# Will this change to a Trainium2 kernel pass its check?

The kernel runs 3 model parts in a row (swinl, vae, smol135) on the 8 cores of one Trainium2 chip. It is written with Tile and Bass and kept as a source tree under src/, which a build step joins into one file. The check builds it, runs it in the instruction-level simulator with the race detector on, and compares the outputs with a reference. The source before the change passes.

## The change

~~~diff
--- a/src/common/stream.py
+++ b/src/common/stream.py
@@ -1,6 +1,9 @@
-RING = 10
+RING = 4
 def rings(m):
     return [[m.tc.alloc_semaphore(f"stream{r}{k}") for k in range(RING)] for r in "ab"]
+def cut(t, view, src, pieces):
+    n = view.shape[1] // pieces
+    return [(t, view[:, n * k : n * k + n], src[:, n * k : n * k + n]) for k in range(pieces)]
 def send(m, ring, loads, first=0, small=(), sem=None):
     q, each = m.nc.sync, -(-len(small) // max(len(loads), 1))
     for n, (_, out, src) in enumerate(loads):
@@ -10,8 +13,9 @@
         q.dma_start(out=out, in_=src).then_inc(ring[i % RING], 16)
         for _, out, src in small[each * n : each * n + each]:
             q.dma_start(out=out, in_=src).then_inc(sem, 16)
-def landed(engine, ring, i):
-    engine.wait_ge(ring[i % RING], 16 * (i // RING + 1))
+def landed(engine, ring, *loads):
+    for i in loads:
+        engine.wait_ge(ring[i % RING], 16 * (i // RING + 1))
 def finished(ring, loads):
     done = {}
     for i, (t, _, _) in enumerate(loads):
--- a/src/smol135/attn.py
+++ b/src/smol135/attn.py
@@ -1,6 +1,7 @@
 from src.common.api import ALU, COPY, EXP, X, XY, ds
+from src.common import stream
 from src.common.order import whole
-from src.smol135 import rms
+from src.smol135 import plan, rms
 from src.smol135.config import BLOCKS, FEATS, HEADS, PAIRS
 COLS = 6
 QK, V_ = ((1, 0, 384), (2, 384, 768)), (3, 768, 960)
@@ -100,12 +101,15 @@
         if t % 6 == 0:
             P.wait_ge(l.act, act + 1 + t // 6)
         if t == BLOCKS:
-            P.wait_ge(l.dve, dve + 1)
+            P.wait_ge(l.dve, dve + 2)
             P.matmul(m.bank[4][:, 32:50], lhsT=m.c.ones32[:], rhs=d.es[:], start=True, stop=True).then_inc(l.pe, 1)
         for j in range(PAIRS):
             lhs = d.vn[:, j, t, :] if t < BLOCKS else d.vnew[:, j % 3, :, :].rearrange("p c i -> p (c i)")
             i = P.matmul(m.bank[3][:, COLS * j : COLS * j + COLS], lhsT=lhs, rhs=d.e[:, t, COLS * j : COLS * j + COLS], start=t + j == 0, stop=t == BLOCKS, skip_group_check=True)
     i.then_inc(l.pe, 1)
+    stream.landed(V, m.rings[1], *plan.WO)
+    V.tensor_copy(d.wo[64:128, :, :], d.wo[0:64, :, :]).then_inc(l.dve, 1)
+    dve += 1
     V.wait_ge(l.act, act + 2)
     V.tensor_reduce(out=d.es[:], in_=d.e[:].rearrange("p t (j c) -> p j t c", c=2), axis=XY, op=ALU.add).then_inc(l.dve, 1)
     V.wait_ge(l.pe, pe + 1)
@@ -132,6 +136,9 @@
     d, l = m.d, m.lanes[2]
     done = {}
     with m.tc.tile_critical(name="decode_attn", done=done):
+        loads = plan.weights(m, 1)
+        m.nc.sync.wait_ge(l.dve, 1)
+        stream.send(m, m.rings[1], loads)
         tokens(m, l)
         as4 = lambda t: t.rearrange("p (r f b) -> p r f b", r=1, b=2)
         rms.run(m, l, 0, d.x[:].unsqueeze(1), "smol135_g_a", as4(d.h[:, 0:10]), pe=0, act=0, dve=2)
@@ -141,8 +148,9 @@
         scores(m, l, pe=6, dve=17)
         softmax(m, l, pe=8, act=3, dve=21)
         mix(m, l, pe=10, act=3, dve=26)
-        out(m, l, pe=12, dve=31)
+        out(m, l, pe=12, dve=32)
+        done |= stream.finished(m.rings[1], loads)
         done[l.act, 5] = whole([d.r, m.c.eps, m.bank[0], d.raw, d.sc, d.e, m.bank[1], m.bank[2]])
-        done[l.dve, 32] = whole([d.every, d.x, d.sq, d.t, d.r, d.h, m.c.vec[1], d.raw, d.swap, d.vnew, d.qa, d.rt, d.qr, d.kr, d.sc, m.c.newmask, d.nx, d.mx, d.m18, d.dg, d.mb, m.c.tab32, d.e, d.es, d.rec, d.rs2, m.c.sel, d.un, d.mix, d.x1, *m.bank])
+        done[l.dve, 33] = whole([d.wo, d.every, d.x, d.sq, d.t, d.r, d.h, m.c.vec[1], d.raw, d.swap, d.vnew, d.qa, d.rt, d.qr, d.kr, d.sc, m.c.newmask, d.nx, d.mx, d.m18, d.dg, d.mb, m.c.tab32, d.e, d.es, d.rec, d.rs2, m.c.sel, d.un, d.mix, d.x1, *m.bank])
         done[l.pe, 13] = whole([m.c.ones, m.c.ones32, d.sq, d.h, d.w3, d.raw, d.swap, m.c.tab16, d.kr, d.qr, d.kt, d.mx, m.c.tab32, d.dg, d.es, d.vn, d.vnew, d.e, d.wo, d.mix, *m.bank])
 
--- a/src/smol135/plan.py
+++ b/src/smol135/plan.py
@@ -1,6 +1,7 @@
-def cache(m, n):
+def cache(m, n, b):
     t, src = (m.d.kn if n == "k" else m.d.vn), m.ins[f"smol135_{n}_past"]
-    return [(t, t[:, 3 * b : 3 * b + 3].rearrange("p h t d -> p h (t d)"), src[b, :, :, :].rearrange("h (p t) d -> p h (t d)", p=128)) for b in range(2)]
+    return [(t, t[:, 3 * b + h].rearrange("p t d -> p (t d)"), src[b, h, :, :].rearrange("(p t) d -> p (t d)", p=128)) for h in range(3)]
+WO = (4,)
 def weights(m, part):
     d, i, out = m.d, m.ins, []
     first = ((d.w3, d.w3[:, :, 0:576], "w_q"), (d.w3, d.w3[:, :, 576:768], "w_k"), (d.w3, d.w3[:, :, 768:960], "w_v"))
--- a/src/swinl/attn.py
+++ b/src/swinl/attn.py
@@ -11,7 +11,7 @@
         P.wait_ge(l.pool, at.pool + p + 1)
         P.wait_ge(l.act, at.act + ACT[f"k{g}"])
         if p % 2 == 0:
-            landed(P, m.rings[0], plan.BIAS0 if g == 0 else plan.BV + g)
+            landed(P, m.rings[0], *plan.BIAS[g])
     if u >= 4:
         P.wait_ge(l.act, at.act + ACT[f"X{u - 4}"])
     ps = unit(m, u)
--- a/src/swinl/back.py
+++ b/src/swinl/back.py
@@ -1,6 +1,5 @@
 from src.common import consts, stream
 from src.common.order import whole
-from src.smol135 import plan as decode_plan
 from src.swinl import ln2, mlp, oproj, out, plan
 from src.vae import plan as vae_plan
 def run(m):
@@ -13,7 +12,7 @@
         oproj.own_half(m, l)
         oproj.run(m, l, pe=1, dve=2)
         m.nc.sync.wait_ge(l.pe, 5)
-        loads = plan.rest(m) + vae_plan.weights(m) + decode_plan.cache(m, "k") + decode_plan.cache(m, "v")
+        loads = plan.rest(m) + vae_plan.weights(m)
         stream.send(m, m.rings[1], loads)
         ln2.run(m, l, pe=1, act=0, dve=2)
         mlp.run(m, l, pe=7, act=7, dve=15)
--- a/src/swinl/front.py
+++ b/src/swinl/front.py
@@ -32,7 +32,7 @@
         ln1.run(m, l, pe=0, act=0, dve=3)
         nc.scalar.preload_act_table_set("natural_log_exp_and_others")
         at = Lanes(pe=7, act=6, dve=20, pool=2)
-        nc.vector.wait_ge(m.rings[0][plan.TABLES], 16)
+        stream.landed(nc.vector, m.rings[0], plan.TABLES)
         nc.vector.tensor_copy(c.tab16[:, 128:256], c.tab32[:, 128:256]).then_inc(l.dve, 1)
         at = at._replace(dve=at.dve + 1)
         steps(m, l, at)
--- a/src/swinl/ln1.py
+++ b/src/swinl/ln1.py
@@ -8,7 +8,7 @@
 def run(m, l, pe, act, dve):
     s, V, S, P = m.s, m.nc.vector, m.nc.scalar, m.nc.tensor
     def stats(t, p):
-        landed(V, m.rings[0], plan.X0 + t)
+        landed(V, m.rings[0], plan.X[t])
         parts = [s.x[:p, t, 384 * c : 384 * c + 384] for c in range(2)]
         norms.token_stats(V, l, parts, s.st[:p, t, :, :], s.mv[:p, t, :], dve + BN[t] - 1)
         S.wait_ge(l.dve, dve + BN[t] + 1)
--- a/src/swinl/mlp.py
+++ b/src/swinl/mlp.py
@@ -17,7 +17,7 @@
 def down(m, l, u):
     s, P = m.s, m.nc.tensor
     if u in (12, 18):
-        landed(P, m.rings[1], plan.DOWN2 if u == 12 else plan.DOWN3)
+        landed(P, m.rings[1], *plan.DOWN[u // 6])
     for f in range(6):
         out = m.bank[6 + f // 3][:, 160 * (f % 3) : 160 * (f % 3) + 160]
         i = P.matmul(out, lhsT=s.wdn[u // 6][:, u % 6, 128 * f : 128 * f + 128], rhs=s.hid[:, u, :], start=u == 0 and f % 3 == 0, stop=u == HIDDEN - 1, skip_group_check=True)
@@ -40,8 +40,8 @@
             P.wait_ge(l.dve, dve + 2 * u - 2)
         if u >= 4:
             P.wait_ge(l.act, act + u - 3)
-        if u == 18:
-            landed(P, m.rings[1], plan.UP3)
+        if u in (12, 18):
+            landed(P, m.rings[1], *plan.UP[u // 6])
         ps = m.bank[UP[u % 4]][:, 0:160]
         for k in range(6):
             i = P.matmul(ps, lhsT=s.wup[u // 6][:, k, 128 * (u % 6) : 128 * (u % 6) + 128], rhs=s.h2t[:, k, :], start=k == 0, stop=k == 5)
--- a/src/swinl/plan.py
+++ b/src/swinl/plan.py
@@ -1,28 +1,31 @@
-from src.common.api import dram, ds
+from src.common.api import AP, dram, ds
+from src.common.stream import cut
 from src.swinl.config import OWN, TILES
-X0, EYE, WQ, WK, TABLES, BIAS0, WV, BV = 0, 3, 4, 5, 6, 7, 8, 9
+X, EYE, WQ, WK, TABLES, BIAS, WV, BV = (0, 1, 2), 3, (4, 5), (6, 7), 8, ((9, 10), (14, 15), (16, 17)), (11, 12), 13
 def front(m):
     s, c, i = m.s, m.c, m.ins
-    bias = lambda g: (s.bias[g], s.bias[g][:], dram(i["swinl_pos_bias"], 896 + 4 * g * 2559, [[1, 128], [2559, 4], [1, 576]]))
+    weight = lambda t, n: cut(t, t[:], rows(i["swinl_" + n]), 2)
+    bias = lambda g: cut(s.bias[g], s.bias[g][:], dram(i["swinl_pos_bias"], 896 + 4 * g * 2559, [[1, 128], [2559, 4], [1, 576]]), 2)
     out = [(s.x, s.x[:p, t, :], i["swinl_x"][128 * t : 128 * t + p, :]) for t, p in TILES]
-    out += [(c.tab32, c.tab32[:, 0:128], m.tables[:, 0:128]), (s.wq, s.wq[:], rows(i["swinl_w_q"])), (s.wk, s.wk[:], rows(i["swinl_w_k"]))]
-    out += [(c.tab32, c.tab32[:, 128:384], m.tables[:, 128:384]), bias(0), (s.wv, s.wv[:], rows(i["swinl_w_v"]))]
-    return out + [(s.bv, s.bv[:], dram(i["swinl_b_v"], 0, [[0, 128], [1, 384]])), bias(1), bias(2)]
+    out += [(c.tab32, c.tab32[:, 0:128], m.tables[:, 0:128])] + weight(s.wq, "w_q") + weight(s.wk, "w_k")
+    out += [(c.tab32, c.tab32[:, 128:384], m.tables[:, 128:384])] + bias(0) + weight(s.wv, "w_v")
+    return out + [(s.bv, s.bv[:], dram(i["swinl_b_v"], 0, [[0, 128], [1, 384]]))] + bias(1) + bias(2)
 def back(m, pid):
     s, i, half = m.s, m.ins, pid % 2
-    out = [(s.xo, s.xo[:80, :, :], i["swinl_x"][ds(half * OWN, OWN), :].rearrange("(s p) d -> p s d", p=80))]
+    out = [(s.wo, s.wo[:, 3 * k : 3 * k + 3, :], rows(i["swinl_w_o"][ds(at * 384, 384), :])) for k, at in enumerate((half, 1 - half))]
+    out += [(s.xo, s.xo[:80, :, :], i["swinl_x"][ds(half * OWN, OWN), :].rearrange("(s p) d -> p s d", p=80))]
     out += [(s.bo, s.bo[0:1, :], i["swinl_b_o"][:].rearrange("(o f) -> o f", o=1))]
     out += [(m.c.edge, m.c.edge[:], m.edges[ds(pid * 128, 128), :]), (m.c.sel, m.c.sel[:], m.halves[:, :]), (m.c.newmask, m.c.newmask[:2, :], m.newmask[:, :])]
-    out = [(s.wo, s.wo[:, 3 * k : 3 * k + 3, :], rows(i["swinl_w_o"][ds(at * 384, 384), :])) for k, at in enumerate((half, 1 - half))] + out
-    return out + [up(m, 0), down(m, 0), up(m, 1), down(m, 1), up(m, 2)]
-DOWN2, UP3, DOWN3 = 0, 1, 2
+    return out + up(m, 0) + down(m, 0) + up(m, 1) + down(m, 1)
+UP, DOWN = {2: (0, 1, 2), 3: (6, 7, 8)}, {2: (3, 4, 5), 3: (9, 10, 11)}
 def rest(m):
-    return [down(m, 2), up(m, 3), down(m, 3)]
+    return up(m, 2) + down(m, 2) + up(m, 3) + down(m, 3)
 def up(m, c):
-    return m.s.wup[c], m.s.wup[c][:], rows(m.ins["swinl_w_up"][:, 768 * c : 768 * c + 768])
+    return cut(m.s.wup[c], m.s.wup[c][:], rows(m.ins["swinl_w_up"][:, 768 * c : 768 * c + 768]), 3)
 def down(m, c):
-    return m.s.wdn[c], m.s.wdn[c][:], rows(m.ins["swinl_w_down"][768 * c : 768 * c + 768, :])
+    return cut(m.s.wdn[c], m.s.wdn[c][:], rows(m.ins["swinl_w_down"][768 * c : 768 * c + 768, :]), 3)
 def rows(view):
+    view = view if isinstance(view, AP) else view[:, :]
     return view.rearrange("(f p) c -> p f c", p=128)
 def pieces():
     spans = [[(c, max(160 * c, 96 * r - 2), min(160 * c + 160, 96 * r + 98, 768)) for c in range(8)] for r in range(8)]
--- a/src/swinl/qkv.py
+++ b/src/swinl/qkv.py
@@ -10,7 +10,7 @@
         before = BANK_BEFORE[name]
         P.wait_ge(*((l.act, at.act + ACT[before]) if before in ACT else (l.dve, at.dve + DVE[before])))
     if name in ("Q0", "K0", "V1"):
-        landed(P, ring, {"Q": plan.WQ, "K": plan.WK, "V": plan.WV}[name[0]])
+        landed(P, ring, *{"Q": plan.WQ, "K": plan.WK, "V": plan.WV}[name[0]])
     bank = m.bank[PROJECT_BANK[name]]
     for f in range(FEATS):
         if name == "Q0":
--- a/src/vae/attn.py
+++ b/src/vae/attn.py
@@ -1,8 +1,9 @@
-from src.common import norms, pipes
+from src.common import norms, pipes, stream
 from src.common.api import ALU, BF16, COPY, EXP, IDENT, X
 from src.common.consts import column
 from src.common.order import whole
 from src.smol135 import keys
+from src.smol135 import plan as decode_plan
 from src.vae.blocks import aggregate
 from src.vae.config import N, SCALE, TILES
 def normed(m):
@@ -55,13 +56,13 @@
                 V.tensor_scalar(out=v.q2[:, o, :], in0=ps, scalar1=SCALE, scalar2=None, op0=ALU.mult).then_inc(l.dve, 1)
         V.wait_ge(l.pe, 9)
         V.tensor_scalar(out=v.row[0:1, :], in0=m.bank[1][0:1, 0:N], scalar1=SCALE, scalar2=None, op0=ALU.mult).then_inc(l.dve, 1)
-        P.wait_ge(l.act, 3)
-        for j, banks in ((0, (2, 3)), (1, (4, 5))):
-            keys.flip(m, l, 4 + j, banks, pe=9 + 2 * j, act=4 + j, dve=6 + j)
-        V.tensor_copy(m.d.wo[64:128, :, :], m.d.wo[0:64, :, :]).then_inc(l.dve, 1)
-        done[l.act, 6] = whole([v.qt, v.q2, m.d.kt, m.c.vec[1], *m.bank])
-        done[l.dve, 9] = whole([m.d.wo, v.row, v.one, v.bk, v.qt, v.q2, m.d.kt, m.c.vec[1], *m.bank])
-        done[l.pe, 13] = whole([v.wq, v.wkt, v.h, v.qt, v.bk, m.d.kn, m.c.tab16, *m.bank])
+        P.wait_ge(l.act, 4)
+        P.wait_ge(l.dve, 6)
+        for j, banks in ((0, (2, 3)), (1, (4, 5)), (2, (7, 0))):
+            keys.flip(m, l, 3 + j, banks, pe=9 + 2 * j, act=4 + j, dve=6 + j)
+        done[l.act, 7] = whole([v.qt, v.q2, m.d.kt, m.c.vec[1], *m.bank])
+        done[l.dve, 9] = whole([v.row, v.one, v.bk, v.qt, v.q2, m.d.kt, m.c.vec[1], *m.bank])
+        done[l.pe, 15] = whole([v.wq, v.wkt, v.h, v.qt, v.bk, m.d.kn, m.c.tab16, *m.bank])
 def scores(m, l):
     v, V, S, P = m.v, m.nc.vector, m.nc.scalar, m.nc.tensor
     for c in range(2):
@@ -93,6 +94,9 @@
     v, l, V, S, P = m.v, m.lanes[0], m.nc.vector, m.nc.scalar, m.nc.tensor
     done = {}
     with m.tc.tile_critical(name="vae_attend", done=done):
+        loads = decode_plan.cache(m, "v", 0) + decode_plan.cache(m, "v", 1) + decode_plan.weights(m, 0)
+        m.nc.sync.wait_ge(l.pe, 2)
+        stream.send(m, m.rings[0], loads)
         scores(m, l)
         rows_of_h(m, l, pe=2, act=2, dve=2)
         V.wait_ge(l.act, 2)
@@ -137,6 +141,7 @@
         V.wait_ge(l.dve, 16)
         V.tensor_copy(v.tail[:].rearrange("p (k t) -> p k t", k=4), v.yt[:, :, 80:96]).then_inc(l.dve, 1)
         S.preload_act_table_set("sqrt_and_others")
+        done |= stream.finished(m.rings[0], loads)
         done[l.act, 7] = whole([v.p, v.sm, v.mx, v.hn, v.ph, v.mix, m.c.vec[1], *m.bank])
         done[l.dve, 17] = whole([v.p, v.sm, v.mx, v.hn, v.pt, v.ph, v.mix, v.yt, v.tail, v.xin, m.c.vec[1], *m.bank])
         done[l.pe, 18] = whole([v.row, v.one, v.q2, v.ht, v.p, v.hn, v.pt, v.ph, v.wv, v.mix, v.wo, m.c.tab16, *m.bank])
--- a/src/vae/blocks.py
+++ b/src/vae/blocks.py
@@ -30,7 +30,7 @@
     v, l, V, S, P = m.v, m.lanes[1], m.nc.vector, m.nc.scalar, m.nc.tensor
     done = {}
     with m.tc.tile_critical(name="vae_first", done=done):
-        loads = decode_plan.weights(m, 0)
+        loads = decode_plan.cache(m, "k", 0)
         m.nc.sync.wait_ge(l.dve, 13)
         stream.send(m, m.rings[0], loads)
         fold_keys(m, l)
@@ -55,18 +55,16 @@
             i = V.bn_stats(out=v.st2l[:, 6 * k : 6 * k + 6], in_=m.bank[FIRST[k]][:, 1 : 1 + N])
         i.then_inc(l.dve, 1)
         S.preload_act_table_set("sqrt_and_others")
-        for j, banks in ((0, (5, 6)), (1, (7, 4))):
-            keys.flip(m, l, j, banks, pe=10 + 2 * j, act=4 + j, dve=14 + j)
         done |= stream.finished(m.rings[0], loads)
-        done[l.act, 6] = whole([v.wkt, v.s1, v.sd, v.sc, v.sh, v.xs, m.c.eps, m.d.kt, *m.bank])
+        done[l.act, 4] = whole([v.wkt, v.s1, v.sd, v.sc, v.sh, v.xs, m.c.eps, *m.bank[:5]])
         done[l.dve, 14] = whole([v.st2l])
-        done[l.dve, 16] = whole([v.wkt, v.ct, v.tmp, v.st1, v.mv, v.d, v.sd, v.sc, v.sh, v.s1, m.d.kt, m.c.vec[1], m.c.edge, *m.bank])
-        done[l.pe, 14] = whole([v.wk, v.wc1, v.mv, v.d, v.s1, m.d.kn, m.c.tab16, m.c.tab32, *m.bank])
+        done[l.dve, 14] = done[l.dve, 14] + whole([v.wkt, v.ct, v.tmp, v.st1, v.mv, v.d, v.sd, v.sc, v.sh, v.s1, m.c.vec[1], m.c.edge, *m.bank[:5]])
+        done[l.pe, 10] = whole([v.wk, v.wc1, v.mv, v.d, v.s1, m.c.tab16, m.c.tab32, *m.bank[:5]])
 def second(m):
     v, l, V, S, P = m.v, m.lanes[0], m.nc.vector, m.nc.scalar, m.nc.tensor
     done = {}
     with m.tc.tile_critical(name="vae_second", done=done):
-        loads = decode_plan.weights(m, 1)
+        loads = decode_plan.cache(m, "k", 1)
         m.nc.sync.wait_ge(l.dve, 11)
         stream.send(m, m.rings[1], loads)
         aggregate(m, l, v.st2)
@@ -91,11 +89,13 @@
             stats(k - 1)
         stats(TILES - 1).then_inc(l.dve, 1)
         S.preload_act_table_set("sqrt_and_others")
-        for j, banks in ((0, (0, 1)), (1, (2, 3))):
-            keys.flip(m, l, 2 + j, banks, pe=6 + 2 * j, act=2 + j, dve=16 + j)
+        for j, banks in ((0, (0, 1)), (1, (2, 3)), (2, (5, 6))):
+            if j == 2:
+                P.wait_ge(l.dve, 13)
+            keys.flip(m, l, j, banks, pe=6 + 2 * j, act=2 + j, dve=16 + j)
         done |= stream.finished(m.rings[1], loads)
-        done[l.act, 4] = whole([v.s2, v.sd, v.sc, v.sh, m.c.eps, m.d.kt, *m.bank])
+        done[l.act, 5] = whole([v.s2, v.sd, v.sc, v.sh, m.c.eps, m.d.kt, *m.bank])
         done[l.dve, 16] = whole([v.st3l])
-        done[l.dve, 18] = whole([v.ct, v.st2, v.mv, v.d, v.sd, v.sc, v.sh, v.s2, v.xin, v.xs, m.d.kt, m.c.vec[1], m.c.edge, *m.bank])
-        done[l.pe, 10] = whole([v.wc2, v.mv, v.d, v.s2, m.d.kn, m.c.tab16, m.c.tab32, *m.bank])
+        done[l.dve, 19] = whole([v.ct, v.st2, v.mv, v.d, v.sd, v.sc, v.sh, v.s2, v.xin, v.xs, m.d.kt, m.c.vec[1], m.c.edge, *m.bank])
+        done[l.pe, 12] = whole([v.wc2, v.mv, v.d, v.s2, m.d.kn, m.c.tab16, m.c.tab32, *m.bank])
 
--- a/src/vae/plan.py
+++ b/src/vae/plan.py
@@ -1,7 +1,8 @@
+from src.common.stream import cut
 def weights(m):
     v, i = m.v, m.ins
     rows = lambda n: i["vae_w_" + n][:, :].rearrange("(k p) o -> p k o", p=128)
-    conv = lambda t, n: (t, t[:].rearrange("p j k o -> p (j k) o"), i["vae_w_" + n][:, :, :].rearrange("j (k p) o -> p (j k) o", p=128))
-    out = [conv(v.wc1, "c1"), (v.wk, v.wk[:], rows("k")), conv(v.wc2, "c2")]
+    conv = lambda t, n: cut(t, t[:].rearrange("p j k o -> p (j k) o"), i["vae_w_" + n][:, :, :].rearrange("j (k p) o -> p (j k) o", p=128), 4)
+    out = conv(v.wc1, "c1") + [(v.wk, v.wk[:], rows("k"))] + conv(v.wc2, "c2")
     return out + [(t, t[:], rows(n)) for t, n in ((v.wq, "q"), (v.wv, "v"), (v.wo, "o"))]
 
~~~

## Review

The diff moves decode key flips 0 and 1 from vae_first to vae_second and flip 3 from vae_second to queries in src/vae/attn.py, and loads the cache in these two files. In blocks.py, which waits, semaphore counts and banks surround the moved flips in first and the loads in first and second?

~~~text
$ cat -n src/vae/blocks.py | sed -n '1,80p'
1	from src.common import norms, pipes, stream
2	from src.common.api import ALU, COPY, SILU
3	from src.common.consts import column
4	from src.common.order import whole
5	from src.smol135 import keys
6	from src.smol135 import plan as decode_plan
7	from src.vae.config import HALO, N, TILES, WIDE
8	FIRST, SECOND = (0, 1, 2, 3), (5, 6, 7, 4)
9	def aggregate(m, l, every):
10	    for k in range(TILES):
11	        i = m.nc.vector.bn_aggr(out=m.v.mv[:, k, :], in_=every[:, :, 6 * k : 6 * k + 6])
12	    i.then_inc(l.dve, 1)
13	def edges(m, l, t, n, act):
14	    V, w = m.nc.vector, t.shape[2]
15	    V.wait_ge(l.act, act)
16	    for a, side in ((0, 0), (w - n, 1)):
17	        i = V.tensor_scalar(out=t[:, :, a : a + n], in0=t[:, :, a : a + n], scalar1=m.c.edge[:, side : side + 1], scalar2=None, op0=ALU.mult)
18	    i.then_inc(l.dve, 1)
19	def fold_keys(m, l):
20	    v, V, S = m.v, m.nc.vector, m.nc.scalar
21	    for e in range(4):
22	        ps = pipes.flips(m, l, e, [v.wk[:, c, 128 * e : 128 * e + 128] for c in range(4)])
23	        if e % 2 == 0:
24	            V.wait_ge(l.pe, e + 1)
25	            V.tensor_copy(v.wkt[:, e, :], ps).then_inc(l.dve, 1)
26	        else:
27	            S.wait_ge(l.pe, e + 1)
28	            S.activation(out=v.wkt[:, e, :], in_=ps, func=COPY).then_inc(l.act, 1)
29	def first(m):
30	    v, l, V, S, P = m.v, m.lanes[1], m.nc.vector, m.nc.scalar, m.nc.tensor
31	    done = {}
32	    with m.tc.tile_critical(name="vae_first", done=done):
33	        loads = decode_plan.weights(m, 0)
34	        m.nc.sync.wait_ge(l.dve, 13)
35	        stream.send(m, m.rings[0], loads)
36	        fold_keys(m, l)
37	        V.tensor_tensor(out=v.ct[:], in0=column(m, "vae_b_c1c", n=4), in1=column(m, "vae_time", n=4), op=ALU.add)
38	        V.tensor_copy(v.tmp[:, :, 0:48].rearrange("p k (r s) -> p k r s", r=4), v.st1[:, 0:4, :].rearrange("p r (k s) -> p k r s", k=4))
39	        V.tensor_copy(v.tmp[:, :, 48:54], v.st1[:, 4, :].rearrange("p (k s) -> p k s", k=4)[:, :, 0:6]).then_inc(l.dve, 1)
40	        V.wait_ge(l.dve, 3)
41	        for k in range(TILES):
42	            i = V.bn_aggr(out=v.mv[:, k, :], in_=v.tmp[:, k, :])
43	        i.then_inc(l.dve, 1)
44	        norms.group_scale(m, l, 4, v.mv, "vae_g_r1", "vae_b_r1", None, pe=4, act=2, dve=4)
45	        S.preload_act_table_set("silu_and_others")
46	        S.wait_ge(l.dve, 12)
47	        for k in range(TILES):
48	            i = S.activation(out=v.s1[:, k, :], in_=v.xs[:, :, k], func=SILU, scale=v.sc[:, k : k + 1], bias=v.sh[:, k : k + 1])
49	        i.then_inc(l.act, 1)
50	        edges(m, l, v.s1, 2, act=4)
51	        P.wait_ge(l.dve, 13)
52	        pipes.conv(m, l, FIRST, v.wc1, v.s1, WIDE - 2)
53	        for k in range(TILES):
54	            V.wait_ge(l.pe, 7 + k)
55	            i = V.bn_stats(out=v.st2l[:, 6 * k : 6 * k + 6], in_=m.bank[FIRST[k]][:, 1 : 1 + N])
56	        i.then_inc(l.dve, 1)
57	        S.preload_act_table_set("sqrt_and_others")
58	        for j, banks in ((0, (5, 6)), (1, (7, 4))):
59	            keys.flip(m, l, j, banks, pe=10 + 2 * j, act=4 + j, dve=14 + j)
60	        done |= stream.finished(m.rings[0], loads)
61	        done[l.act, 6] = whole([v.wkt, v.s1, v.sd, v.sc, v.sh, v.xs, m.c.eps, m.d.kt, *m.bank])
62	        done[l.dve, 14] = whole([v.st2l])
63	        done[l.dve, 16] = whole([v.wkt, v.ct, v.tmp, v.st1, v.mv, v.d, v.sd, v.sc, v.sh, v.s1, m.d.kt, m.c.vec[1], m.c.edge, *m.bank])
64	        done[l.pe, 14] = whole([v.wk, v.wc1, v.mv, v.d, v.s1, m.d.kn, m.c.tab16, m.c.tab32, *m.bank])
65	def second(m):
66	    v, l, V, S, P = m.v, m.lanes[0], m.nc.vector, m.nc.scalar, m.nc.tensor
67	    done = {}
68	    with m.tc.tile_critical(name="vae_second", done=done):
69	        loads = decode_plan.weights(m, 1)
70	        m.nc.sync.wait_ge(l.dve, 11)
71	        stream.send(m, m.rings[1], loads)
72	        aggregate(m, l, v.st2)
73	        norms.group_scale(m, l, 4, v.mv, "vae_g_r2", "vae_b_r2", v.ct[:], pe=0, act=0, dve=1)
74	        S.preload_act_table_set("silu_and_others")
75	        S.wait_ge(l.dve, 10)
76	        for k in range(TILES):
77	            i = S.activation(out=v.s2[:, k, :], in_=m.bank[FIRST[k]][:, 0 : WIDE - 2], func=SILU, scale=v.sc[:, k : k + 1], bias=v.sh[:, k : k + 1])
78	        i.then_inc(l.act, 1)
79	        edges(m, l, v.s2, 1, act=2)
80	        P.wait_ge(l.dve, 11)
~~~

In vae_first the old flips used banks 5, 6, 7 and 4; vae_second reads FIRST banks 0 to 3 at line 77, so those must stay occupied by first until then. The open banks are then the question: in the rest of second, which banks does the convolution write, and which counts does each engine reach before the third flip on banks 5 and 6?

~~~text
$ cat -n src/vae/blocks.py | sed -n '80,102p'
80	        P.wait_ge(l.dve, 11)
81	        pipes.conv(m, l, SECOND, v.wc2, v.s2, N)
82	        def residual(k):
83	            V.wait_ge(l.pe, 3 + k)
84	            V.scalar_tensor_tensor(out=v.xin[:, k, :], in0=m.bank[SECOND[k]][:, 0:N], scalar=column(m, "vae_b_c2c", k), in1=v.xs[:, HALO : HALO + N, k], op0=ALU.add, op1=ALU.add).then_inc(l.dve, 1)
85	        def stats(k):
86	            V.wait_ge(l.dve, 12 + k)
87	            return V.bn_stats(out=v.st3l[:, 6 * k : 6 * k + 6], in_=v.xin[:, k, :])
88	        residual(0)
89	        for k in range(1, TILES):
90	            residual(k)
91	            stats(k - 1)
92	        stats(TILES - 1).then_inc(l.dve, 1)
93	        S.preload_act_table_set("sqrt_and_others")
94	        for j, banks in ((0, (0, 1)), (1, (2, 3))):
95	            keys.flip(m, l, 2 + j, banks, pe=6 + 2 * j, act=2 + j, dve=16 + j)
96	        done |= stream.finished(m.rings[1], loads)
97	        done[l.act, 4] = whole([v.s2, v.sd, v.sc, v.sh, m.c.eps, m.d.kt, *m.bank])
98	        done[l.dve, 16] = whole([v.st3l])
99	        done[l.dve, 18] = whole([v.ct, v.st2, v.mv, v.d, v.sd, v.sc, v.sh, v.s2, v.xin, v.xs, m.d.kt, m.c.vec[1], m.c.edge, *m.bank])
100	        done[l.pe, 10] = whole([v.wc2, v.mv, v.d, v.s2, m.d.kn, m.c.tab16, m.c.tab32, *m.bank])
~~~

The diff passes l, a group number, banks and three counts to keys.flip of src/smol135/keys.py, which blocks.py imports at line 5. Which waits does flip place, how many increments does it give, and which cache slices does it read?

~~~text
$ cat -n src/smol135/keys.py | sed -n '1,40p'
1	from src.common import pipes
2	from src.common.api import COPY
3	def flip(m, l, j, banks, pe, act, dve):
4	    d, V, S = m.d, m.nc.vector, m.nc.scalar
5	    for a, b, bank in ((0, 8, banks[0]), (8, 11, banks[1])):
6	        ps = pipes.flips(m, l, bank, [d.kn[:, j, t, :] for t in range(a, b)])
7	        out = d.kt[:, j, a:b, :].rearrange("p t k -> p (t k)")
8	        if a == 0:
9	            V.wait_ge(l.pe, pe + 1)
10	            V.tensor_copy(out, ps).then_inc(l.dve, 1)
11	        else:
12	            S.wait_ge(l.pe, pe + 2)
13	            S.activation(out=out, in_=ps, func=COPY).then_inc(l.act, 1)
~~~

Lines 83 to 88 count one vector increment per residual, each with its own bank of SECOND (5, 6, 7, 4), and line 86 takes 12 for residual 0, so 13 follows the reads of banks 5 and 6; keys.py gives one increment on each of vector and scalar per flip. The diff now puts flips 3 to 5 in src/vae/attn.py on banks 2, 3, 4, 5, 7 and 0. Which readers of those banks are covered by act 4 and dve 6?

~~~text
$ cat -n src/vae/attn.py | sed -n '9,88p'
9	    v, l, V, S = m.v, m.lanes[1], m.nc.vector, m.nc.scalar
10	    done = {}
11	    with m.tc.tile_critical(name="vae_normed", done=done):
12	        aggregate(m, l, v.st3)
13	        norms.group_scale(m, l, 0, v.mv, "vae_g_at", "vae_b_at", None, pe=0, act=0, dve=1)
14	        S.preload_act_table_set("exp_and_others")
15	        V.wait_ge(l.dve, 9)
16	        S.wait_ge(l.dve, 9)
17	        for k in range(TILES):
18	            sc, sh = v.sc[:, k : k + 1], v.sh[:, k : k + 1]
19	            if k < 2:
20	                V.tensor_scalar(out=v.h[:, k, :], in0=v.xin[:, k, :], scalar1=sc, scalar2=sh, op0=ALU.mult, op1=ALU.add).then_inc(l.dve, 1)
21	            else:
22	                S.activation(out=v.h[:, k, :], in_=v.xin[:, k, :], func=IDENT, scale=sc, bias=sh).then_inc(l.act, 1)
23	        done[l.act, 3] = whole([v.h, v.xin, v.sd, v.sc, v.sh, m.c.eps])
24	        done[l.dve, 11] = whole([v.h, v.xin, v.st3, v.mv, v.d, v.sd, v.sc, v.sh, m.c.vec[1], m.bank[0]])
25	        done[l.pe, 2] = whole([v.mv, v.d, m.c.tab32, m.bank[0]])
26	def queries(m):
27	    v, l, V, S, P = m.v, m.lanes[2], m.nc.vector, m.nc.scalar, m.nc.tensor
28	    done = {}
29	    with m.tc.tile_critical(name="vae_queries", done=done):
30	        V.memset(v.row[:], 0.0)
31	        V.memset(v.one[:], 1.0)
32	        V.tensor_copy(v.bk[:], column(m, "vae_b_k", n=4)).then_inc(l.dve, 1)
33	        pipes.dense(m, l, (1, 2, 3, 4), v.wq, v.h, N)
34	        for o in range(TILES):
35	            ps, b = m.bank[1 + o][:, 0:N], column(m, "vae_b_q", o)
36	            if o % 2 == 0:
37	                S.wait_ge(l.pe, o + 1)
38	                S.activation(out=v.qt[:, o, :], in_=ps, func=IDENT, bias=b).then_inc(l.act, 1)
39	            else:
40	                V.wait_ge(l.pe, o + 1)
41	                V.tensor_scalar(out=v.qt[:, o, :], in0=ps, scalar1=b, scalar2=None, op0=ALU.add).then_inc(l.dve, 1)
42	        P.wait_ge(l.act, 2)
43	        P.wait_ge(l.dve, 3)
44	        pipes.dense(m, l, (5, 6, 7, 0), v.wkt, v.qt, N)
45	        for e in range(TILES):
46	            i = P.matmul(m.bank[1][0:1, 0:N], lhsT=v.bk[:, e : e + 1], rhs=v.qt[:, e, :], start=e == 0, stop=e == TILES - 1)
47	        i.then_inc(l.pe, 1)
48	        for o in range(TILES):
49	            ps = m.bank[(5, 6, 7, 0)[o]][:, 0:N]
50	            if o % 2 == 0:
51	                S.wait_ge(l.pe, 5 + o)
52	                S.activation(out=v.q2[:, o, :], in_=ps, func=COPY, scale=SCALE).then_inc(l.act, 1)
53	            else:
54	                V.wait_ge(l.pe, 5 + o)
55	                V.tensor_scalar(out=v.q2[:, o, :], in0=ps, scalar1=SCALE, scalar2=None, op0=ALU.mult).then_inc(l.dve, 1)
56	        V.wait_ge(l.pe, 9)
57	        V.tensor_scalar(out=v.row[0:1, :], in0=m.bank[1][0:1, 0:N], scalar1=SCALE, scalar2=None, op0=ALU.mult).then_inc(l.dve, 1)
58	        P.wait_ge(l.act, 3)
59	        for j, banks in ((0, (2, 3)), (1, (4, 5))):
60	            keys.flip(m, l, 4 + j, banks, pe=9 + 2 * j, act=4 + j, dve=6 + j)
61	        V.tensor_copy(m.d.wo[64:128, :, :], m.d.wo[0:64, :, :]).then_inc(l.dve, 1)
62	        done[l.act, 6] = whole([v.qt, v.q2, m.d.kt, m.c.vec[1], *m.bank])
63	        done[l.dve, 9] = whole([m.d.wo, v.row, v.one, v.bk, v.qt, v.q2, m.d.kt, m.c.vec[1], *m.bank])
64	        done[l.pe, 13] = whole([v.wq, v.wkt, v.h, v.qt, v.bk, m.d.kn, m.c.tab16, *m.bank])
65	def scores(m, l):
66	    v, V, S, P = m.v, m.nc.vector, m.nc.scalar, m.nc.tensor
67	    for c in range(2):
68	        ps = m.bank[1 + c][:N, 0:384]
69	        P.matmul(ps, lhsT=v.row[:], rhs=v.one[:], start=True, stop=False)
70	        for k in range(TILES):
71	            i = P.matmul(ps, lhsT=v.q2[:, k, :], rhs=v.ht[:, k, 384 * c : 384 * c + 384], start=False, stop=k == TILES - 1)
72	        i.then_inc(l.pe, 1)
73	        V.wait_ge(l.pe, c + 1)
74	        i = V.tensor_reduce(out=v.mx[:N, c : c + 1], in_=ps, axis=X, op=ALU.max, negate=True)
75	    i.then_inc(l.dve, 1)
76	    V.wait_ge(l.dve, 1)
77	    V.tensor_tensor(out=v.mx[:N, 2:3], in0=v.mx[:N, 0:1], in1=v.mx[:N, 1:2], op=ALU.min).then_inc(l.dve, 1)
78	    S.wait_ge(l.dve, 2)
79	    for c in range(2):
80	        S.activation(out=v.p[:N, 384 * c : 384 * c + 384], in_=m.bank[1 + c][:N, 0:384], func=EXP, bias=v.mx[:N, 2:3], accum_out=v.sm[:N, c : c + 1]).then_inc(l.act, 1)
81	def rows_of_h(m, l, pe, act, dve):
82	    v, V, S = m.v, m.nc.vector, m.nc.scalar
83	    for n in range(3):
84	        ps = pipes.flips(m, l, 3 + n, [v.ht[:, k, 128 * t : 128 * t + 128] for t in (2 * n, 2 * n + 1) for k in range(4)])
85	        out = v.hn[:, 2 * n : 2 * n + 2, :].rearrange("p t c -> p (t c)")
86	        if n < 2:
87	            V.wait_ge(l.pe, pe + n + 1)
88	            V.tensor_copy(out, ps).then_inc(l.dve, 1)
~~~

Lines 36 to 57 give act 4 after the reads of banks 5 and 7 and dve 6 after those of banks 6, 0 and 1; that orders flips 3 to 5 in queries. The diff cuts RING from 10 to 4 in stream.py and splits the loads. Does send wait for the previous transfer on a ring semaphore before it issues the next, and what does finished report as done?

~~~text
$ cat -n src/common/stream.py | sed -n '1,40p'
1	RING = 10
2	def rings(m):
3	    return [[m.tc.alloc_semaphore(f"stream{r}{k}") for k in range(RING)] for r in "ab"]
4	def send(m, ring, loads, first=0, small=(), sem=None):
5	    q, each = m.nc.sync, -(-len(small) // max(len(loads), 1))
6	    for n, (_, out, src) in enumerate(loads):
7	        i = first + n
8	        if i >= RING:
9	            q.wait_ge(ring[i % RING], 16 * (i // RING))
10	        q.dma_start(out=out, in_=src).then_inc(ring[i % RING], 16)
11	        for _, out, src in small[each * n : each * n + each]:
12	            q.dma_start(out=out, in_=src).then_inc(sem, 16)
13	def landed(engine, ring, i):
14	    engine.wait_ge(ring[i % RING], 16 * (i // RING + 1))
15	def finished(ring, loads):
16	    done = {}
17	    for i, (t, _, _) in enumerate(loads):
18	        done.setdefault((ring[i % RING], 16 * (i // RING + 1)), []).append(t[:])
19	    return done
~~~

The same diff moves loads of kn, vn, w3, wo and the decode weights to later blocks. Who else calls stream or plan in src/swinl and src/vae?

~~~text
$ grep -rnE 'stream\.|rings|landed|decode_plan|\b(kn|vn|kt|w3|wo)\b|tile_pool|alloc_|\.(first|second|normed|queries|attend)\(|lanes =|semaphore' src
src/swinl/mlp.py:3:from src.common.stream import landed
src/swinl/mlp.py:20:        landed(P, m.rings[1], plan.DOWN2 if u == 12 else plan.DOWN3)
src/swinl/mlp.py:44:            landed(P, m.rings[1], plan.UP3)
src/swinl/front.py:23:        stream.send(m, m.rings[0], first)
src/swinl/front.py:30:        stream.send(m, m.rings[0], second, len(first), late, m.latesem)
src/swinl/front.py:35:        nc.vector.wait_ge(m.rings[0][plan.TABLES], 16)
src/swinl/front.py:41:        done |= stream.finished(m.rings[0], first + second)
src/swinl/front.py:47:        done[l.act, act] = whole([c.vec[0], c.eps, s.mv, s.rs, s.ht, s.kt, s.p, s.mx, s.pt, s.ln, s.rec, *m.bank])
src/swinl/front.py:48:        done[l.pe, pe] = whole([c.tab16, c.ones, s.h, s.ht, s.wq, s.wk, s.wv, *s.bias, s.qz, s.kt, s.v, s.p, s.pt, c.rows[0], *m.bank])
src/swinl/attn.py:2:from src.common.stream import landed
src/swinl/attn.py:14:            landed(P, m.rings[0], plan.BIAS0 if g == 0 else plan.BV + g)
src/swinl/attn.py:22:        i = P.matmul(out, lhsT=s.qz[:, g, h % 4, 128 * t : 128 * t + n], rhs=s.kt[:, g, :], start=False, stop=True)
src/swinl/plan.py:16:    out = [(s.wo, s.wo[:, 3 * k : 3 * k + 3, :], rows(i["swinl_w_o"][ds(at * 384, 384), :])) for k, at in enumerate((half, 1 - half))] + out
src/swinl/back.py:3:from src.smol135 import plan as decode_plan
src/swinl/back.py:16:        loads = plan.rest(m) + vae_plan.weights(m) + decode_plan.cache(m, "k") + decode_plan.cache(m, "v")
src/swinl/back.py:17:        stream.send(m, m.rings[1], loads)
src/swinl/back.py:22:        done |= stream.finished(m.rings[1], loads)
src/swinl/back.py:26:        done[l.pe, 33] = whole([m.c.rows[1], m.c.tab16, m.c.ones, s.xo, s.bo, s.mixo, *s.mixr, s.wo, s.h2, s.h2t, *s.wup, *s.wdn, s.hid, s.x1, *m.bank])
src/swinl/qkv.py:3:from src.common.stream import landed
src/swinl/qkv.py:8:    ring = m.rings[0]
src/swinl/qkv.py:13:        landed(P, ring, {"Q": plan.WQ, "K": plan.WK, "V": plan.WV}[name[0]])
src/swinl/qkv.py:30:        landed(q, m.rings[0], plan.BV)
src/swinl/qkv.py:33:        q.activation(out=s.kt[:, n, :], in_=bank[:, 0:320], func=IDENT, bias=column(m, "swinl_b_k", n)).then_inc(l.act, 1)
src/swinl/ln1.py:4:from src.common.stream import landed
src/swinl/ln1.py:11:        landed(V, m.rings[0], plan.X0 + t)
src/swinl/ln1.py:23:    landed(V, m.rings[0], plan.EYE)
src/swinl/oproj.py:15:            P.matmul(ps, lhsT=s.mixo[:, g, 80 * k : 80 * k + 80], rhs=s.wo[:, g, cols], start=False, stop=False)
src/swinl/oproj.py:18:            i = P.matmul(ps, lhsT=s.mixr[g][:, 80 * k : 80 * k + 80], rhs=s.wo[:, 3 + g, cols], start=False, stop=g == 2)
src/vae/attn.py:61:        V.tensor_copy(m.d.wo[64:128, :, :], m.d.wo[0:64, :, :]).then_inc(l.dve, 1)
src/vae/attn.py:62:        done[l.act, 6] = whole([v.qt, v.q2, m.d.kt, m.c.vec[1], *m.bank])
src/vae/attn.py:63:        done[l.dve, 9] = whole([m.d.wo, v.row, v.one, v.bk, v.qt, v.q2, m.d.kt, m.c.vec[1], *m.bank])
src/vae/attn.py:64:        done[l.pe, 13] = whole([v.wq, v.wkt, v.h, v.qt, v.bk, m.d.kn, m.c.tab16, *m.bank])
src/vae/attn.py:133:        pipes.dense(m, l, (0, 1, 2, 7), v.wo, v.mix, N)
src/vae/attn.py:142:        done[l.pe, 18] = whole([v.row, v.one, v.q2, v.ht, v.p, v.hn, v.pt, v.ph, v.wv, v.mix, v.wo, m.c.tab16, *m.bank])
src/vae/plan.py:6:    return out + [(t, t[:], rows(n)) for t, n in ((v.wq, "q"), (v.wv, "v"), (v.wo, "o"))]
src/vae/blocks.py:6:from src.smol135 import plan as decode_plan
src/vae/blocks.py:33:        loads = decode_plan.weights(m, 0)
src/vae/blocks.py:35:        stream.send(m, m.rings[0], loads)
src/vae/blocks.py:60:        done |= stream.finished(m.rings[0], loads)
src/vae/blocks.py:61:        done[l.act, 6] = whole([v.wkt, v.s1, v.sd, v.sc, v.sh, v.xs, m.c.eps, m.d.kt, *m.bank])
(73 lines in all)
~~~

Lines 8 to 10 of stream.py make the queue wait for the previous transfer on the same semaphore, and finished lists each load under its own count; where tiles and lanes are set stays open. WO = (4,) in the diff relies on the order of weights: which list does part 1 give?

~~~text
$ cat -n src/smol135/plan.py | sed -n '1,30p'
1	def cache(m, n):
2	    t, src = (m.d.kn if n == "k" else m.d.vn), m.ins[f"smol135_{n}_past"]
3	    return [(t, t[:, 3 * b : 3 * b + 3].rearrange("p h t d -> p h (t d)"), src[b, :, :, :].rearrange("h (p t) d -> p h (t d)", p=128)) for b in range(2)]
4	def weights(m, part):
5	    d, i, out = m.d, m.ins, []
6	    first = ((d.w3, d.w3[:, :, 0:576], "w_q"), (d.w3, d.w3[:, :, 576:768], "w_k"), (d.w3, d.w3[:, :, 768:960], "w_v"))
7	    for t, view, n in (first, ((d.wg, d.wg[:], "w_gate"), (d.wu, d.wu[:], "w_up")))[part]:
8	        src = i["smol135_" + n]
9	        out += [(t, view[:, 0:4, :], src[0:512, :].rearrange("(k p) o -> p k o", p=128)), (t, view[0:64, 4, :], src[512:576, :])]
10	    if part:
11	        out += [(d.wo, d.wo[0:64, :, :], i["smol135_w_o"][:, :].rearrange("(h d) o -> d h o", d=64))]
12	        out += [(d.wd, d.wd[:96, :, :], i["smol135_w_down"][:, :].rearrange("(j p) o -> p j o", p=96))]
13	    return out
~~~

The placement matters because the diff delays the loads of kn, vn and the decode weights: at which lines are these tiles given memory, and where are the passes called in order?

~~~text
$ grep -rnE 'tile_pool|\.tile\(|offset|\.(first|second|normed|queries|attend|heads|attention)\(|[^_]alloc_|Lanes\(|def (place|run|tiles|pool)|kn\b.*=|release|, ?(kn|vn|w3)\b' src
src/swinl/ln2.py:4:def run(m, l, pe, act, dve):
src/swinl/mlp.py:33:def run(m, l, pe, act, dve):
src/swinl/front.py:18:def run(m):
src/swinl/front.py:34:        at = Lanes(pe=7, act=6, dve=20, pool=2)
src/swinl/back.py:6:def run(m):
src/swinl/ln1.py:8:def run(m, l, pe, act, dve):
src/swinl/oproj.py:6:def run(m, l, pe, dve):
src/schedule.py:15:def run(tc, ins, outs):
src/schedule.py:32:        vae_blocks.first(m)
src/schedule.py:34:        vae_blocks.second(m)
src/schedule.py:36:        vae_attn.normed(m)
src/schedule.py:38:        vae_attn.queries(m)
src/schedule.py:39:        vae_attn.attend(m)
src/common/arena.py:56:            t = nc.alloc_sbuf_tensor_at(e[0], [128, *e[2:]], e[1], offset=base + at)
src/common/arena.py:65:    m.bank = [nc.alloc_psum_tensor(f"bank{b}", [128, 512], F32) for b in range(8)]
src/common/stream.py:3:    return [[m.tc.alloc_semaphore(f"stream{r}{k}") for k in range(RING)] for r in "ab"]
src/common/order.py:4:    return Lanes(*(m.tc.alloc_semaphore(f"{name}_{e}") for e in Lanes._fields))
src/common/consts.py:12:def place(m):
src/common/consts.py:35:    m.vecsem, m.latesem = m.tc.alloc_semaphore("vectors"), m.tc.alloc_semaphore("late_vectors")
src/common/api.py:13:def dram(t, offset, dims):
src/common/api.py:15:    return bass.AP(a.tensor, a.offset + offset, dims)
src/smol135/attn.py:131:def run(m):
src/smol135/rms.py:4:def run(m, l, bank, x, gain, out, pe, act, dve):
src/smol135/plan.py:2:    t, src = (m.d.kn if n == "k" else m.d.vn), m.ins[f"smol135_{n}_past"]
src/smol135/prep.py:4:def run(m):
src/build.py:89:            self.edits.append((n.lineno, n.col_offset, n.end_col_offset, new))
src/build.py:95:                self.edit(n.lineno, n.col_offset, n.id, new)
src/build.py:103:                        self.edits.append((a.lineno, a.col_offset, a.end_col_offset, f"{a.name} as {self.prefix}{short}"))
src/build.py:105:                        self.edits.append((a.lineno, a.col_offset, a.end_col_offset, f"{a.name}, {short} as {self.prefix}{short}"))
src/build.py:108:            self.edits.append((n.lineno, n.col_offset, n.end_col_offset, "global " + ", ".join(self.prefix + x for x in n.names)))
src/build.py:112:            self.edit(n.lineno, line.index(n.name.encode(), line.index(b"class " if isinstance(n, ast.ClassDef) else b"def ", n.col_offset) + 4), n.name, self.prefix + n.name)
src/build.py:181:    def place(name):
~~~

The list of plan.py puts wo at index 4 after two loads each of wg and wu, so WO = (4,) fits, and wd is index 5. The grep shows tiles put at fixed offsets by arena.py line 56. Which span does each of kn, vn, kt, w3, wg, wu, wo and wd have, and which vision or VAE tiles lie on them?

~~~text
$ cat -n src/common/arena.py | sed -n '1,75p'
1	from types import SimpleNamespace
2	from src.common.api import BF16, F32, U8
3	SBUF_BYTES = 207 * 1024
4	B, F = BF16, F32
5	CONST = [
6	    ("c_tab32", F, 384), ("c_tab16", B, 256), ("c_ones", B, 128), ("c_ones32", F, 128), ("c_eps", F, 2),
7	    ("c_rows0", B, 128), ("c_vec0", F, 18), ("c_rows1", B, 128), ("c_vec1", F, 106), ("c_edge", F, 2), ("c_sel", F, 8), ("c_newmask", F, 36),
8	    ("v_xs", B, 100, 4), ("v_st1", F, 8, 48),
9	]
10	ATT = [
11	    ("s_x", B, 3, 768), ("s_h", B, 3, 768), ("s_ht", B, 6, 320), ("s_wq", B, 6, 384), ("s_wk", B, 6, 384), ("s_wv", B, 6, 384),
12	    ("s_bias0", B, 4, 576), ("s_bias1", B, 4, 576), ("s_bias2", B, 4, 576), ("s_bv", B, 384),
13	    ("s_qt", B, 3, 320), ("s_qz", B, 3, 4, 320), ("s_kt", B, 3, 320), ("s_v", B, 3, 384), ("s_p", B, 15, 384), ("s_mx", F, 32),
14	    ("s_pt", B, 4, 2, 1024), ("s_ln", F, 320), ("s_rec", F, 2, 320), ("s_st", F, 3, 2, 6), ("s_mv", F, 3, 2), ("s_rs", F, 6),
15	]
16	ATT_NEXT = [
17	    ("v_wc1", B, 3, 4, 512), ("v_wk", B, 4, 512), ("v_wkt", B, 4, 512), ("v_wc2", B, 3, 4, 512), ("v_wq", B, 4, 512), ("v_wv", B, 4, 512), ("v_wo", B, 4, 512),
18	    ("d_kn", B, 6, 11, 128), ("d_vn", B, 6, 11, 128),
19	]
20	BACK = [
21	    ("s_mix0", B, 2, 160), ("s_mix1", B, 2, 160), ("s_mix2", B, 2, 160), ("s_mixr0", B, 160), ("s_mixr1", B, 160), ("s_mixr2", B, 160),
22	    ("s_xl", B, 160, 4), ("s_xr", B, 160, 2), ("s_st1", F, 4, 2, 6), ("s_yo", B, 2, 768),
23	    ("s_st2", F, 2, 2, 6), ("s_mv2", F, 2, 2), ("s_rs2", F, 4), ("s_nb2", F, 2),
24	]
25	BACK_LOW = [
26	    ("s_mixo", B, 3, 160), ("s_wo", B, 6, 768), ("s_xo", B, 2, 768), ("s_bo", B, 768), ("s_h2", B, 2, 768), ("s_h2t", B, 6, 160), ("s_x1", B, 2, 2, 768), ("s_hid", B, 24, 160),
27	]
28	BACK_NEXT = [
29	    ("d_raw", B, 896), ("d_swap", B, 896), ("d_vnew", B, 3, 2, 64), ("d_sc", F, 12, 36), ("d_e", B, 12, 36), ("d_qa", F, 3, 18), ("d_qr", B, 2, 9, 2), ("d_kr", B, 3, 2),
30	    ("d_nx", F, 18), ("d_mx", F, 18), ("d_m18", F, 1), ("d_dg", F, 18), ("d_mb", F, 18), ("d_es", F, 18), ("d_rec", F, 18), ("d_rs2", F, 18, 2), ("d_un", F, 18, 2), ("d_mix", B, 2, 9),
31	    ("d_x", F, 5, 2), ("d_sq", B, 80), ("d_r", F, 32), ("d_t", F, 80), ("d_h", B, 80), ("d_every", B, 8, 64), ("d_x1", F, 5, 2), ("d_x1all", F, 8, 10),
32	    ("d_hid", B, 32), ("d_gs", F, 32), ("d_part", F, 80), ("d_parts", F, 8, 80), ("d_tot", F, 80), ("d_y2", B, 80), ("d_yo", B, 640), ("d_rt", F, 2, 2, 2),
33	]
34	MLPW = [(f"s_w{n}{c}", B, 6, 768) for c in range(4) for n in ("up", "dn")]
35	MLPW_NEXT = [
36	    ("d_kt", B, 6, 11, 128), ("d_wo", B, 9, 576), ("d_w3", B, 5, 960), ("d_wg", B, 5, 192), ("d_wu", B, 5, 192), ("d_wd", B, 2, 576),
37	    ("v_tmp", F, 4, 54), ("v_mv", F, 4, 2), ("v_d", F, 4), ("v_sd", F, 4), ("v_sc", F, 4), ("v_sh", F, 4), ("v_ct", F, 4), ("v_xin", F, 4, 96), ("v_s1", B, 4, 100), ("v_s2", B, 4, 98),
38	    ("v_st2l", F, 24), ("v_st2", F, 8, 24), ("v_st3l", F, 24), ("v_st3", F, 8, 24), ("v_h", B, 4, 96), ("v_ht", B, 4, 768), ("v_qt", B, 4, 96), ("v_q2", B, 4, 96),
39	    ("v_row", B, 96), ("v_bk", B, 4), ("v_hn", B, 6, 512), ("v_p", B, 768), ("v_mx", F, 4), ("v_sm", F, 4), ("v_one", B, 384), ("v_pt", B, 6, 96), ("v_ph", B, 4, 96),
40	    ("v_mix", B, 4, 96), ("v_yt", B, 4, 96), ("v_tail", B, 64), ("v_yo", B, 512),
41	]
42	STRETCHES = ((CONST,), (ATT, ATT_NEXT), (BACK + BACK_LOW,), (MLPW, MLPW_NEXT))
43	def size(entry):
44	    n = 4 if entry[1] == F32 else 2
45	    for d in entry[2:]:
46	        n *= d
47	    return -(-n // 32) * 32
48	def draw(m, stack):
49	    nc = m.nc
50	    stack.enter_context(nc.sbuf_tensor("arena", [128, SBUF_BYTES], U8))
51	    base = nc.sbuf_base - SBUF_BYTES
52	    for owner in "csvd":
53	        setattr(m, owner, SimpleNamespace())
54	    def lay(entries, at):
55	        for e in entries:
56	            t = nc.alloc_sbuf_tensor_at(e[0], [128, *e[2:]], e[1], offset=base + at)
57	            setattr(getattr(m, e[0][0]), e[0][2:], t)
58	            at += size(e)
59	        return at
60	    top = 0
61	    for uses in STRETCHES:
62	        low = top + sum(map(size, BACK)) if uses[0][0] is BACK[0] else None
63	        top = max([lay(u, top) for u in uses] + ([lay(BACK_NEXT, low)] if low else []))
64	        assert top <= SBUF_BYTES, (uses[0][0][0], top)
65	    m.bank = [nc.alloc_psum_tensor(f"bank{b}", [128, 512], F32) for b in range(8)]
66	    s = m.s
67	    s.bias, s.mix, s.mixr = ([getattr(s, f"{n}{g}") for g in range(3)] for n in ("bias", "mix", "mixr"))
68	    s.wup, s.wdn = ([getattr(s, f"w{n}{c}") for c in range(4)] for n in ("up", "dn"))
~~~

The same grep shows src/schedule.py calling the blocks in order at lines 32 to 39. What runs between the blocks, in particular where does st2l become st2 and where is the decode prep placed relative to the moved cache loads?

~~~text
$ cat -n src/schedule.py | sed -n '1,55p'
1	from contextlib import ExitStack
2	from concourse import mybir
3	from src.common import arena, consts, exchange, order, stream
4	from src.common.api import BF16, ds
5	from src.smol135 import attn as decode_attn
6	from src.smol135 import mlp as decode_mlp
7	from src.smol135 import prep as decode_prep
8	from src.swinl import back as swinl_back
9	from src.swinl import front as swinl_front
10	from src.swinl import plan as swinl_plan
11	from src.vae import attn as vae_attn
12	from src.vae import blocks as vae_blocks
13	class Machine:
14	    pass
15	def run(tc, ins, outs):
16	    with ExitStack() as stack:
17	        m = Machine()
18	        m.tc, m.nc, m.ins, m.outs = tc, tc.nc, ins, outs
19	        arena.draw(m, stack)
20	        m.lanes = [order.lanes(m, n) for n in "abc"]
21	        m.rings = stream.rings(m)
22	        consts.place(m)
23	        nc, s, v = m.nc, m.s, m.v
24	        m.y0, m.y1 = nc.dram_tensor("y0_all", [1280, 768], BF16), nc.dram_tensor("y1_all", [768, 512], BF16)
25	        nc.gpsimd.memset(v.xs[:], 0.0)
26	        swinl_front.run(m)
27	        exchange.swap(m, s.mixr, s.mix)
28	        swinl_back.run(m)
29	        exchange.scatter(m, v.xs, s.xl, swinl_plan.pieces(), lambda: swinl_back.stats(m), v.st1, s.st1[:].rearrange("p k c s -> p (k c s)"))
30	        swinl_back.rows(m)
31	        decode_prep.run(m)
32	        vae_blocks.first(m)
33	        exchange.gather(m, v.st2, v.st2l[:], "R p f -> S p R f")
34	        vae_blocks.second(m)
35	        exchange.gather(m, v.st3, v.st3l[:], "R p f -> S p R f")
36	        vae_attn.normed(m)
37	        exchange.gather(m, v.ht[:].rearrange("p k (r t) -> p k r t", r=8), v.h[:], "R p k t -> S p k R t")
38	        vae_attn.queries(m)
39	        vae_attn.attend(m)
40	        exchange.gather(m, m.d.every, v.tail[:], "R p f -> S p R f")
41	        vae_attn.rows(m)
42	        exchange.collect(m, m.y0, lambda r: m.y0[160 * r : 160 * r + 160, :].rearrange("(s p) d -> p s d", p=80), s.yo[:80])
43	        exchange.collect(m, m.y1, lambda r: m.y1[96 * r : 96 * r + 96, :], v.yo[:96, :])
44	        store(m, 0, m.y0, s.yo[:80], lambda t: t[0:160, :].rearrange("(s p) d -> p s d", p=80), 160)
45	        store(m, 1, m.y1, v.yo[:96, :], lambda t: t[0:96, :], 96)
46	        decode_attn.run(m)
47	        exchange.gather(m, m.d.x1all, m.d.x1[:].rearrange("p f b -> p (f b)"), "R p f -> S p R f")
48	        decode_mlp.share(m)
49	        exchange.gather(m, m.d.parts, m.d.part[:], "R p f -> S p R f")
50	        decode_mlp.total(m)
51	        nc.sync.dma_start(out=outs[2][:, :], in_=m.d.yo[:16, 0:576])
52	def store(m, n, there, mine, own, first):
53	    for arm in m.tc.SwitchCoreId([mybir.EngineType.SP], n=exchange.ARMS):
54	        if arm.logical % 8 == 0:
55	            m.nc.sync.dma_start(out=own(m.outs[n]), in_=mine)
~~~

The arena lines show that kn and vn share memory only with front tiles of ATT, and kt, wo, w3, wg, wu and wd with the wup and wdn tiles of MLPW; the schedule runs front and back before vae_first, while the contents of decode prep, called at line 31, stay unread. front.py sends two groups on one ring with a split index: do the new indices of the diff still match the split there?

~~~text
$ cat -n src/swinl/front.py | sed -n '14,52p'
14	        else:
15	            (qkv.project if kind in "KQV" else qkv.evacuate)(m, l, name, at)
16	    for p in range(PAIRS):
17	        qkv.spread(m, l, p, at)
18	def run(m):
19	    nc, c, s, l = m.nc, m.c, m.s, m.lanes[0]
20	    done = {}
21	    with m.tc.tile_critical(name="swinl_front", done=done):
22	        first = plan.front(m)
23	        stream.send(m, m.rings[0], first)
24	        m.pid_dve = nc.vector.snap(nc.vector.partition_id())
25	        m.half_dve = nc.vector.snap(m.pid_dve % 2)
26	        pid = nc.sync.snap(nc.sync.partition_id())
27	        second = plan.back(m, pid)
28	        late = consts.late(m)
29	        nc.sync.wait_ge(l.dve, 3)
30	        stream.send(m, m.rings[0], second, len(first), late, m.latesem)
31	        consts.load(m, l)
32	        ln1.run(m, l, pe=0, act=0, dve=3)
33	        nc.scalar.preload_act_table_set("natural_log_exp_and_others")
34	        at = Lanes(pe=7, act=6, dve=20, pool=2)
35	        nc.vector.wait_ge(m.rings[0][plan.TABLES], 16)
36	        nc.vector.tensor_copy(c.tab16[:, 128:256], c.tab32[:, 128:256]).then_inc(l.dve, 1)
37	        at = at._replace(dve=at.dve + 1)
38	        steps(m, l, at)
39	        nc.scalar.preload_act_table_set("sqrt_and_others")
40	        pe, act, dve, pool = at.pe + len(PE), at.act + len(ACT), at.dve + len(DVE), at.pool + PAIRS
41	        done |= stream.finished(m.rings[0], first + second)
42	        for g in range(3):
43	            done[l.dve, at.dve + DVE[f"N{g}"]] = [s.mix[g][:]]
44	        done[m.vecsem, 16 * len(consts.EARLY)] = [c.rows[0][:]]
45	        done[m.latesem, 16 * len(late)] = [c.rows[1][:]]
46	        done[l.pool, pool] = whole([s.qz, s.qt, s.p])
47	        done[l.act, act] = whole([c.vec[0], c.eps, s.mv, s.rs, s.ht, s.kt, s.p, s.mx, s.pt, s.ln, s.rec, *m.bank])
48	        done[l.pe, pe] = whole([c.tab16, c.ones, s.h, s.ht, s.wq, s.wk, s.wv, *s.bias, s.qz, s.kt, s.v, s.p, s.pt, c.rows[0], *m.bank])
49	        done[l.dve, dve] = done.get((l.dve, dve), []) + whole([c.tab16, c.tab32, c.ones, c.ones32, c.eps, c.vec[0], s.bo, c.rows1, s.x, s.h, s.st, s.mv, s.rs, s.ht, s.qt, s.v, s.bv, s.mx, s.pt, s.rec, *m.bank])
~~~

Yes for the first half: front.py lines 22 to 30 split between plan.front and plan.back by len(first), so the diff's indices follow the list, and line 41 takes every load of these two lists. Among the changed counts not yet checked are those of the wo copy in mix: in src/smol135/attn.py, which waits stand before and after the hunk, and is the matrix read of wo ordered after the copy?

~~~text
$ cat -n src/smol135/attn.py | sed -n '93,150p'
93	    for h in range(2):
94	        S.wait_ge(l.dve, dve + 4 + h)
95	        S.activation(out=d.e[:, 6 * h : 6 * h + 6, :], in_=d.sc[:, 6 * h : 6 * h + 6, :], func=EXP).then_inc(l.act, 1)
96	    S.preload_act_table_set("sqrt_and_others")
97	def mix(m, l, pe, act, dve):
98	    d, V, P = m.d, m.nc.vector, m.nc.tensor
99	    for t in range(BLOCKS + 1):
100	        if t % 6 == 0:
101	            P.wait_ge(l.act, act + 1 + t // 6)
102	        if t == BLOCKS:
103	            P.wait_ge(l.dve, dve + 1)
104	            P.matmul(m.bank[4][:, 32:50], lhsT=m.c.ones32[:], rhs=d.es[:], start=True, stop=True).then_inc(l.pe, 1)
105	        for j in range(PAIRS):
106	            lhs = d.vn[:, j, t, :] if t < BLOCKS else d.vnew[:, j % 3, :, :].rearrange("p c i -> p (c i)")
107	            i = P.matmul(m.bank[3][:, COLS * j : COLS * j + COLS], lhsT=lhs, rhs=d.e[:, t, COLS * j : COLS * j + COLS], start=t + j == 0, stop=t == BLOCKS, skip_group_check=True)
108	    i.then_inc(l.pe, 1)
109	    V.wait_ge(l.act, act + 2)
110	    V.tensor_reduce(out=d.es[:], in_=d.e[:].rearrange("p t (j c) -> p j t c", c=2), axis=XY, op=ALU.add).then_inc(l.dve, 1)
111	    V.wait_ge(l.pe, pe + 1)
112	    V.reciprocal(d.rec[:], m.bank[4][:, 32:50]).then_inc(l.dve, 1)
113	    V.wait_ge(l.dve, dve + 2)
114	    V.tensor_tensor(out=d.rs2[:], in0=d.rec[:].unsqueeze(2).broadcast_to([128, 18, 2]), in1=m.c.sel[:, 0:2].unsqueeze(1).broadcast_to([128, 18, 2]), op=ALU.mult).then_inc(l.dve, 1)
115	    V.wait_ge(l.pe, pe + 2)
116	    V.wait_ge(l.dve, dve + 3)
117	    V.tensor_tensor(out=d.un[:], in0=m.bank[3][:, 0:36].rearrange("p (j c) -> p j c", c=2), in1=d.rs2[:], op=ALU.mult).then_inc(l.dve, 1)
118	    V.wait_ge(l.dve, dve + 4)
119	    V.tensor_tensor(out=d.mix[:].rearrange("p b h -> p (b h)"), in0=d.un[:, :, 0], in1=d.un[:, :, 1], op=ALU.add).then_inc(l.dve, 1)
120	def out(m, l, pe, dve):
121	    d, V, P = m.d, m.nc.vector, m.nc.tensor
122	    P.wait_ge(l.dve, dve)
123	    for f in range(FEATS):
124	        n = 128 if f < 4 else 64
125	        for h in range(HEADS):
126	            i = P.matmul(m.bank[5][:n, 2 * f : 2 * f + 2], lhsT=d.wo[:, h, 128 * f : 128 * f + n], rhs=d.mix[:, :, h], start=h == 0, stop=h == HEADS - 1)
127	    i.then_inc(l.pe, 1)
128	    V.wait_ge(l.pe, pe + 1)
129	    V.tensor_tensor(out=d.x1[:, 0:4, :].rearrange("p f b -> p (f b)"), in0=m.bank[5][:, 0:8], in1=d.x[:, 0:4, :].rearrange("p f b -> p (f b)"), op=ALU.add)
130	    V.tensor_tensor(out=d.x1[:64, 4, :], in0=m.bank[5][:64, 8:10], in1=d.x[:64, 4, :], op=ALU.add).then_inc(l.dve, 1)
131	def run(m):
132	    d, l = m.d, m.lanes[2]
133	    done = {}
134	    with m.tc.tile_critical(name="decode_attn", done=done):
135	        tokens(m, l)
136	        as4 = lambda t: t.rearrange("p (r f b) -> p r f b", r=1, b=2)
137	        rms.run(m, l, 0, d.x[:].unsqueeze(1), "smol135_g_a", as4(d.h[:, 0:10]), pe=0, act=0, dve=2)
138	        m.nc.scalar.preload_act_table_set("exp_and_others")
139	        project(m, l, pe=1, act=1, dve=6)
140	        rope(m, l, pe=4, act=3, dve=11)
141	        scores(m, l, pe=6, dve=17)
142	        softmax(m, l, pe=8, act=3, dve=21)
143	        mix(m, l, pe=10, act=3, dve=26)
144	        out(m, l, pe=12, dve=31)
145	        done[l.act, 5] = whole([d.r, m.c.eps, m.bank[0], d.raw, d.sc, d.e, m.bank[1], m.bank[2]])
146	        done[l.dve, 32] = whole([d.every, d.x, d.sq, d.t, d.r, d.h, m.c.vec[1], d.raw, d.swap, d.vnew, d.qa, d.rt, d.qr, d.kr, d.sc, m.c.newmask, d.nx, d.mx, d.m18, d.dg, d.mb, m.c.tab32, d.e, d.es, d.rec, d.rs2, m.c.sel, d.un, d.mix, d.x1, *m.bank])
147	        done[l.pe, 13] = whole([m.c.ones, m.c.ones32, d.sq, d.h, d.w3, d.raw, d.swap, m.c.tab16, d.kr, d.qr, d.kt, d.mx, m.c.tab32, d.dg, d.es, d.vn, d.vnew, d.e, d.wo, d.mix, *m.bank])
~~~

Yes: attn.py line 122 makes the tensor engine wait for vector before wo is read at line 126; the hunk adds one vector increment, and the waits on l.dve in mix, the value 32 for out and the final 33 all move by one. Not read: the counting of reused semaphores across the blocks, decode prep, and the helpers for flips, group scale and convolution. Does the changed kernel pass the check?

## Verdict

1. The change splits transfers over rings of 4, and moves key flips, cache and weight loads and the wo copy later.
2. Ring reuse: stream.py lines 8 to 10 wait for the previous transfer on a semaphore; landed and finished use the same modulus. The front.py split uses len(first), and plan.py puts wo at index 4. Closed.
3. PSUM in vae_second: the third flip overwrites banks 5 and 6. Lines 8 and 82 to 86 of blocks.py give dve 12 for residual 0 (bank 5) and 13 for residual 1 (bank 6); the flip waits for 13. Closed.
4. PSUM in queries: banks 5 and 7 are read by act 4, banks 6 and 0 by dve 5, bank 1 by dve 6, banks 2 to 4 earlier. The new waits are act 4 and dve 6. Final counts: 4+3=7, 6+3=9, 9+6=15. Closed.
5. SBUF: arena.py puts kn and vn over ATT, and kt, wo, w3, wg, wu, wd over MLPW; schedule.py runs front and back earlier. Flips in vae_second read kn 0 to 2 while its load writes 3 to 5. Closed on placement.
6. Decode: vector waits for wo, copies it, then es is dve+2; out waits for 32, end 33. Closed.
7. Open: the counting of reused rings and lanes across the blocks, which was not read; vae_first and vae_second already used both. It likely holds. The banks weigh most and are ordered.

Forecast: passes.

## The check

~~~text
tile_stack_swinl_vae_smol135.py: 32 modules, 1411 lines
Relative error of output 0 in the simulator: 3.998e-03
Relative error of output 1 in the simulator: 4.599e-03
Relative error of output 2 in the simulator: 5.481e-03
1 passed
~~~

## What the pass rests on

The check passed, with relative errors of at most 5.481e-03. The wait for dve 13 before the third flip of vae_second is the candidate for what the safety rests on. Does flips in pipes, which keys.flip calls, place any wait of its own before it writes its bank?

~~~text
$ grep -rnE 'def |wait_ge|matmul|transpose|then_inc' src/common/pipes.py
2:def dense(m, l, banks, w, src, n):
5:            i = m.nc.tensor.matmul(m.bank[banks[o]][:, 0:n], lhsT=w[:, k, 128 * o : 128 * o + 128], rhs=src[:, k, :], start=k == 0, stop=k == 3)
6:        i.then_inc(l.pe, 1)
7:def conv(m, l, banks, w, src, n):
11:                i = m.nc.tensor.matmul(m.bank[banks[o]][:, 0:n], lhsT=w[:, j, k, 128 * o : 128 * o + 128], rhs=src[:, k, j : j + n], start=j + k == 0, stop=j + k == 5)
12:        i.then_inc(l.pe, 1)
13:def flips(m, l, bank, blocks):
16:        i = m.nc.tensor.transpose(out=ps[:, 128 * n : 128 * n + 128], in_=block, identity=m.c.eye)
17:    i.then_inc(l.pe, 1)
~~~

Which exact lines now hold the wait for dve 13, and does any other tensor-engine wait stand between the convolution and the third flip?

~~~text
$ cat -n src/vae/blocks.py | sed -n '62,101p'
62	        done[l.pe, 10] = whole([v.wk, v.wc1, v.mv, v.d, v.s1, m.c.tab16, m.c.tab32, *m.bank[:5]])
63	def second(m):
64	    v, l, V, S, P = m.v, m.lanes[0], m.nc.vector, m.nc.scalar, m.nc.tensor
65	    done = {}
66	    with m.tc.tile_critical(name="vae_second", done=done):
67	        loads = decode_plan.cache(m, "k", 1)
68	        m.nc.sync.wait_ge(l.dve, 11)
69	        stream.send(m, m.rings[1], loads)
70	        aggregate(m, l, v.st2)
71	        norms.group_scale(m, l, 4, v.mv, "vae_g_r2", "vae_b_r2", v.ct[:], pe=0, act=0, dve=1)
72	        S.preload_act_table_set("silu_and_others")
73	        S.wait_ge(l.dve, 10)
74	        for k in range(TILES):
75	            i = S.activation(out=v.s2[:, k, :], in_=m.bank[FIRST[k]][:, 0 : WIDE - 2], func=SILU, scale=v.sc[:, k : k + 1], bias=v.sh[:, k : k + 1])
76	        i.then_inc(l.act, 1)
77	        edges(m, l, v.s2, 1, act=2)
78	        P.wait_ge(l.dve, 11)
79	        pipes.conv(m, l, SECOND, v.wc2, v.s2, N)
80	        def residual(k):
81	            V.wait_ge(l.pe, 3 + k)
82	            V.scalar_tensor_tensor(out=v.xin[:, k, :], in0=m.bank[SECOND[k]][:, 0:N], scalar=column(m, "vae_b_c2c", k), in1=v.xs[:, HALO : HALO + N, k], op0=ALU.add, op1=ALU.add).then_inc(l.dve, 1)
83	        def stats(k):
84	            V.wait_ge(l.dve, 12 + k)
85	            return V.bn_stats(out=v.st3l[:, 6 * k : 6 * k + 6], in_=v.xin[:, k, :])
86	        residual(0)
87	        for k in range(1, TILES):
88	            residual(k)
89	            stats(k - 1)
90	        stats(TILES - 1).then_inc(l.dve, 1)
91	        S.preload_act_table_set("sqrt_and_others")
92	        for j, banks in ((0, (0, 1)), (1, (2, 3)), (2, (5, 6))):
93	            if j == 2:
94	                P.wait_ge(l.dve, 13)
95	            keys.flip(m, l, j, banks, pe=6 + 2 * j, act=2 + j, dve=16 + j)
96	        done |= stream.finished(m.rings[1], loads)
97	        done[l.act, 5] = whole([v.s2, v.sd, v.sc, v.sh, m.c.eps, m.d.kt, *m.bank])
98	        done[l.dve, 16] = whole([v.st3l])
99	        done[l.dve, 19] = whole([v.ct, v.st2, v.mv, v.d, v.sd, v.sc, v.sh, v.s2, v.xin, v.xs, m.d.kt, m.c.vec[1], m.c.edge, *m.bank])
100	        done[l.pe, 12] = whole([v.wc2, v.mv, v.d, v.s2, m.d.kn, m.c.tab16, m.c.tab32, *m.bank])
~~~

No: the grep shows no wait_ge in pipes.py, and lines 78 to 95 of blocks.py hold no tensor-engine wait between the convolution and the third flip except line 94. The kernel is run without lines 93 and 94. Does the race detector report the flip on bank 5 or 6 against the residual read at line 82?

Line 94 of src/vae/blocks.py keeps the tensor engine from transposing into banks 5 and 6 before vector has read the second convolution from them. Residual 0 reads bank 5 and takes dve to 12, residual 1 reads bank 6 and takes it to 13. The vector wait in keys.flip orders vector after the flip and does not hold the tensor engine. Without line 94 nothing orders the read at line 82 before the transpose in pipes.py line 16, so the kernel should fail with a data race on bank 5 or 6.

~~~diff
--- a/src/vae/blocks.py
+++ b/src/vae/blocks.py
@@ -90,8 +90,6 @@
         stats(TILES - 1).then_inc(l.dve, 1)
         S.preload_act_table_set("sqrt_and_others")
         for j, banks in ((0, (0, 1)), (1, (2, 3)), (2, (5, 6))):
-            if j == 2:
-                P.wait_ge(l.dve, 13)
             keys.flip(m, l, j, banks, pe=6 + 2 * j, act=2 + j, dve=16 + j)
         done |= stream.finished(m.rings[1], loads)
         done[l.act, 5] = whole([v.s2, v.sd, v.sc, v.sh, m.c.eps, m.d.kt, *m.bank])
~~~

Data race: the race detector should raise RaceCondition between the tensor engine's transpose into bank 5 (or bank 6) and the vector read of that bank by the residual at line 82 of src/vae/blocks.py.

~~~text
tile_stack_swinl_vae_smol135.py: 32 modules, 1409 lines
E   concourse.bass_interp.WorkerRaceCondition: Worker process crashed during simulation: 1 (exit code 1), 2 (exit code 1), 3 (exit code 1), 4 (exit code 1), 5 (exit code 1), 6 (exit code 1), 7 (exit code 1), 8 (exit code 1)
E   Worker 1 raised bass_rust.PsumBankConflict: PSUM bank conflict (core 0): PE WRITE(bank5) and the earlier DVE READ(bank5) both use PSUM bank 5, partitions 0-31, and nothing orders them: the earlier instruction is DVE instruction #159 and engine PE is only synchronized with DVE instructions through #158. Two engines may not access one 2048-byte PSUM bank within the same 32-partition quadrant at the same time, reads included and whether or not their bytes overlap (here partitions 0-127 on DVE and 0-127 on PE): the bank is one single-ported RAM per partition and the hardware does not arbitrate. On trn2 the NEFF runs to completion and NRT reports TRAINIUM_NC_ERROR_TYPE_PSUM_COLLISION (NRT_EXEC_COMPLETED_WITH_ERR, code 1004), a colliding read can return corrupted data and a colliding Activation or DVE write is mostly dropped; measured for every pairing of a PE write, an Activation read or write and a DVE read or write in one block, clean across quadrants and across banks. Order the two with a semaphore wait, or put them on different banks. (neuron-cc's scheduler fences such pairs, in a
E   Prior Instruction I-2697 : DVE TensorScalarPtr wait:S[a_pe]>=66 out=[dt.float32@timed_kernel/v_xin_216_set:[[384, 128], [1, 96]]] in=[dt.float32@bank5_set:[[512, 128], [1, 96]], dt.float32@timed_kernel/c_vec1_102_set+66:[[106, 128], [1, 1]], dt.bfloat16@timed_kernel/v_xs_106_set+8:[[400, 128], [4, 96]]] op0=AluOpType.add reverse0=False op1=AluOpType.add reverse1=False apply_transpose=False is_tensor_scalar_addr=False is_scalar_tensor_tensor=True is_tensor_tensor_scan=False negate_second_output=False  update:S[a_dve]++1 layer=timed_kernel
E   Current Instruction I-2743 :  PE Matmult out=[dt.bfloat16@bank5_set:[[1024, 128], [1, 128]]] in=[dt.bfloat16@timed_kernel/c_tab16_95_set:[[256, 128], [1, 128]], dt.bfloat16@timed_kernel/d_kn_137_set+2816:[[8448, 128], [1, 128]]] start_tensor_calc=True stop_tensor_calc=True is_transpose=True tile_size=(128, 128) tile_position=(0, 0)  layer=timed_kernel
E   Prior READ AP: PhysicalAccessPattern(ap=[[512, 128], [1, 96]], offset=0, dtype=dt.float32, dynamic_ap_info=None, memref='bank5', memsetref='bank5_set', shape_register=None, bass_ap=None)
E   Current WRITE AP: PhysicalAccessPattern(ap=[[1024, 128], [1, 128]], offset=0, dtype=dt.bfloat16, dynamic_ap_info=None, memref='bank5', memsetref='bank5_set', shape_register=None, bass_ap=None)
E   Prior Instruction Traceback:
E     File "test_sim_stack_swinl_vae_smol135.py", line 1161, in test_tile_stack_swinl_vae_smol135
E       _rtest()
E     File "test_sim_stack_swinl_vae_smol135.py", line 867, in test_tile_stack_swinl_vae_smol135
E       _ret = tile_stack_swinl_vae_smol135_kernel(tc, ins, outs)
E     File "src/main.py:22, in tile_stack_swinl_vae_smol135_kernel
E       schedule__run(tc, ins, outs)
E     File "src/schedule.py:34, in schedule__run
E       vae_blocks__second(m)
E     File "src/vae/blocks.py:86, in vae_blocks__second
E       residual(0)
E     File "src/vae/blocks.py:82, in residual
E       V.scalar_tensor_tensor(out=v.xin[:, k, :], in0=m.bank[vae_blocks__SECOND[k]][:, 0:vae_config__N], scalar=common_consts__column(m, "vae_b_c2c", k), in1=v.xs[:, vae_config__HALO : vae_config__HALO + vae_config__N, k], op0=common_api__ALU.add, op1=common_api__ALU.add).then_inc(l.dve, 1)
E   Current Instruction Traceback:
E     File "test_sim_stack_swinl_vae_smol135.py", line 1161, in test_tile_stack_swinl_vae_smol135
E       _rtest()
E     File "test_sim_stack_swinl_vae_smol135.py", line 867, in test_tile_stack_swinl_vae_smol135
E       _ret = tile_stack_swinl_vae_smol135_kernel(tc, ins, outs)
E     File "src/main.py:22, in tile_stack_swinl_vae_smol135_kernel
E       schedule__run(tc, ins, outs)
E     File "src/schedule.py:34, in schedule__run
E       vae_blocks__second(m)
E     File "src/vae/blocks.py:93, in vae_blocks__second
E       smol135_keys__flip(m, l, j, banks, pe=6 + 2 * j, act=2 + j, dve=16 + j)
E     File "src/smol135/keys.py:6, in smol135_keys__flip
E       ps = common_pipes__flips(m, l, bank, [d.kn[:, j, t, :] for t in range(a, b)])
E     File "src/common/pipes.py:16, in common_pipes__flips
E       i = m.nc.tensor.transpose(out=ps[:, 128 * n : 128 * n + 128], in_=block, identity=m.c.eye)
E   (The other workers' errors are in this exception's `raised`, and on stderr.)
1 failed
~~~

## Why

In vae_second (src/vae/blocks.py) the third key flip transposes into banks 5 and 6, which hold convolution output that residuals 0 and 1 read on vector. Those residuals raise l.dve to 12 and 13, and the tensor engine's wait for 13 stands before the flip. The change passed with that wait. With it removed, worker 1 raised PsumBankConflict on bank 5, between the read at line 82 and the transpose at src/common/pipes.py line 16. The runs do not isolate bank 6, the waits in queries, the ring reuse or the moved loads. The flips of vae_second held where a tensor-engine wait covered the earlier reads of their banks by other engines, and the kernel failed when the third flip lost that wait.

Read before the verdict: src/vae/blocks.py:1-80, src/vae/blocks.py:80-102, src/smol135/keys.py:1-40, src/vae/attn.py:9-88, src/common/stream.py:1-40, src/smol135/plan.py:1-30, src/common/arena.py:1-75, src/schedule.py:1-55, src/swinl/front.py:14-52, src/smol135/attn.py:93-150.
